# Will this change to a Trainium2 kernel pass its check?

The kernel runs 3 model parts in a row (pe, gru, lumina) on the 8 cores of one Trainium2 chip. It is written with Tile and Bass and kept as a source tree under src/, which a build step joins into one file. The check builds it, runs it in the instruction-level simulator with the race detector on, and compares the outputs with a reference. The source before the change passes.

## The change

~~~diff
--- a/src/pe/attention.py
+++ b/src/pe/attention.py
@@ -2,55 +2,45 @@
 from src.common import attend
 from src.common.warm import warm
 from src.pe import config as c
-from src.pe.qkv import BIAS, count
+from src.pe.qkv import BIAS, count, group
 AF = mybir.ActivationFunctionType
 ALU = mybir.AluOpType
 AX = mybir.AxisListType
 BLOCKS = (0, 256, 512, 768, 1024)
 Q, PER = 256, 5
-PAIRS, THREE = (6, 0, 4), 10
 FLOOR, UNSAFE = 2.0**-60, 2.0**-58
 def head(h):
     return slice(64 * h, 64 * h + 64)
-def group(row):
-    return max(g for g, (at, _) in enumerate(c.GROUPS) if at <= row)
 def pair_of(n):
-    if n < THREE:
-        return (0, 4)[n % 2], n - 2
-    return PAIRS[(n - THREE) % 3], n - 3 if n > THREE else -1
+    return (0, 4)[n % 2]
 def scores(nc, a, t, s, turns, n):
-    b, (pair, before) = n // PER, pair_of(n)
-    units = (2 * group(BLOCKS[b]) + 1, 2 * group(256 * (n % PER)))
-    s.ex.wait(nc.tensor, before + 1)
+    b = n // PER
+    units = (group("Q", BLOCKS[b]), group("K", 256 * (n % PER)))
+    s.ex.wait(nc.tensor, n - 1)
     s.ro.wait(nc.tensor, max(count(turns, "dve", "kq", m) for m in units))
     if n == 0:
         s.ht.wait(nc.tensor, 10)
     if n == 1:
-        s.t1.wait(nc.tensor, max(count(turns, "dve", "kq", m) for m in (2, 4)))
-    if n == THREE:
-        s.t1.wait(nc.tensor, count(turns, "dve", "kq", 5))
-        s.vv.wait(nc.tensor, 5)
+        s.t1.wait(nc.tensor, max(count(turns, "dve", "kq", m) for m in (1, 2)))
     q = slice(BLOCKS[b], BLOCKS[b] + Q)
     for kt in range(2):
         j = 2 * (n % PER) + kt
         for h in range(2):
-            last = nc.tensor.matmul(a.bank(pair + h, Q, at=Q * kt), lhsT=t["K"][head(h), 128 * j : 128 * j + 128], rhs=t["Q"][head(h), q], start=True, stop=True, skip_group_check=True)
+            last = nc.tensor.matmul(a.bank(pair_of(n) + h, Q, at=Q * kt), lhsT=t["K"][head(h), 128 * j : 128 * j + 128], rhs=t["Q"][head(h), q], start=True, stop=True, skip_group_check=True)
     s.st2.up(last)
 def exponentials(nc, a, t, s, n):
-    u = group(BLOCKS[n // PER])
+    u = group("Q", BLOCKS[n // PER]) // 2
     s.bd.wait(nc.scalar, u + 1)
     s.st2.wait(nc.scalar, n + 1)
     s.po.wait(nc.scalar, n - 2)
-    s.ex.up(nc.scalar.activation(t["PT"][:, n % 3, :], a.bank(pair_of(n)[0], 1024), AF.Exp, bias=t["ksm"][:, BIAS + u : BIAS + u + 1], scale=c.SCALE))
+    s.ex.up(nc.scalar.activation(t["PT"][:, n % 3, :], a.bank(pair_of(n), 1024), AF.Exp, bias=t["ksm"][:, BIAS + u : BIAS + u + 1], scale=c.SCALE))
 def weigh(nc, a, t, s, turns, n):
     b = n // PER
     s.ex.wait(nc.tensor, n + 1)
     if n % PER == 0:
         s.nd.wait(nc.tensor, 2 * b - 2)
-    if n == 0:
-        s.nk.wait(nc.tensor, count(turns, "dve", "XY", 4))
-    if n == PER:
-        s.t1.wait(nc.tensor, count(turns, "dve", "kq", 3))
+    if n in (0, PER):
+        s.nk.wait(nc.tensor, count(turns, "dve", "XY", 4 if n == 0 else 1))
     s.vv.wait(nc.tensor, min(n + 1, 5))
     for kt in range(2):
         j = 2 * (n % PER) + kt
@@ -102,17 +92,4 @@
     s.fm.up(v.tensor_reduce(out=t["fm"][0:1, 6:7], in_=a.bank(0, 128, rows=slice(0, 1)), axis=AX.X, op=ALU.min))
     s.fm.wait(v, 7)
     s.fg.up(v.tensor_scalar(t["flag"][:, :], t["fm"][0:1, 6:7], UNSAFE, None, ALU.is_le))
-def programs(nc, a, t, k, s, turns, late):
-    steps = PER * len(BLOCKS)
-    for n in range(2):
-        scores(nc, a, t, s, turns, n)
-    for n in range(steps):
-        if n + 2 < steps:
-            scores(nc, a, t, s, turns, n + 2)
-        exponentials(nc, a, t, s, n)
-        weigh(nc, a, t, s, turns, n)
-        late(n)
-        if n % PER == PER - 1:
-            divide(nc, a, t, k, s, n // PER)
-    report(nc, a, t, s)
 
--- a/src/pe/attention_true_max.py
+++ b/src/pe/attention_true_max.py
@@ -1,7 +1,7 @@
 from concourse import mybir
 from src.common import attend
 from src.pe import config as c
-from src.pe.attention import BLOCKS, PAIRS, PER, Q, head, slots
+from src.pe.attention import BLOCKS, PER, Q, head, pair_of, slots
 AF = mybir.ActivationFunctionType
 CHUNKS = ((0, 512), (512, 512), (1024, 256))
 LABEL = "scores_beyond_the_bound"
@@ -29,7 +29,7 @@
 def block(nc, a, t, b):
     q, bank = slice(BLOCKS[b], BLOCKS[b] + Q), 2 + b % 2
     for n in range(PER):
-        pair = PAIRS[n % 3]
+        pair = pair_of(n)
         for kt in range(2):
             j = 2 * n + kt
             for h in range(2):
--- a/src/pe/config.py
+++ b/src/pe/config.py
@@ -6,5 +6,5 @@
 FIRST = 512
 G, E = 96, 64
 STEPS, SEQ = 6, 16
-GROUPS = ((0, 256), (256, 512), (768, 512))
+GROUPS = {"K": ((0, 256), (256, 512), (768, 512)), "Q": ((0, 512), (512, 256), (768, 512))}
 
--- a/src/pe/front.py
+++ b/src/pe/front.py
@@ -4,15 +4,17 @@
 from src.lumina import load as l_load
 from src.lumina import mod
 from src.pe import attention, attention_true_max, ln_a, load, proj, qkv
-PE = """H6 M H6 T0 H2 T1 H1 T2 B K0 T3 Q0 T4 x0 V0 T5 c0 c1 T6 c2 c3 K1 T7 T8 c4 c5 y0 T9 x1 k0 q0
-        K2 k1 V1 x2 k2"""
-ACT = "T0 T1 W T2 B K0 T3 Q0 T4 V0 T5 c0 c1 T6 c2 c3 K1 T7 T8 c4 c5 T9 K2 V1"
+def names(op, *numbers):
+    return " ".join(f"{op}{n}" for n in numbers)
+LAST = attention.PER * len(attention.BLOCKS)
+PE = """H6 M H6 T0 H2 T1 H1 T2 B K0 T3 T4 x0 V0 Q0 T5 c0 c1 T6 c2 c3 K1 T7 T8 c4 c5 y0 T9 x1 k0 q0 K2 k1 V1 x2 k2
+        s0 V2 s1 s2 w0 V3 s3 w1 s4 w2 V4 s5 w3 s6 w4 Q1 s7 w5 s8 w6 y1 s9 w7 q1 Q2a s10 w8 Q2b s11 w9 s12 w10 y2
+        s13 w11 q2 """ + " ".join(f"s{n + 2} w{n}" for n in range(12, LAST - 2)) + f" w{LAST - 2} w{LAST - 1}"
+ACT = "T0 T1 W T2 B K0 T3 T4 V0 Q0 T5 c0 c1 T6 c2 c3 K1 T7 T8 c4 c5 T9 K2 V1 e0 V2 e1 e2 V3 e3 V4 e4 e5 Q1 e6 e7 e8 e9 Q2 " + names("e", *range(10, LAST))
 DVE = """S0 G0 S1 N0 G1 S2 N1 G2 A W N2 S3 G3 S4 N3 G4 S5 N4 G5 x0 S6 N5 G6 X0 S7 N6 G7 S8 N7 G8 S9 N8 G9 y0 N9
-         x1 Y0 X1 k0 q0 k1 x2 X2 Z0 k2"""
-POOL = "R0 R1 R2 R3 R4 D0 R5 D1 R6 D2 R7 D3 R8 D4 D5 R9"
-LATE = (("V2 Q1a", "V2", ""), ("Q1b V3", "Q1 V3", "y1"), ("y1 V4 q1", "V4", "Y1 q1 Z1"), ("", "", ""), ("Q2a", "", ""),
-        ("Q2b", "Q2", "y2"), ("y2", "", "Y2 Z2"), ("q2", "", "q2"))
-TURNS = Turns(**{e: " ".join([p, *(step[i] for step in LATE)]) for i, (e, p) in enumerate((("pe", PE), ("act", ACT), ("dve", DVE)))})
+         x1 Y0 X1 k0 q0 x2 X2 Z0 k1 k2 d0 y1 Y1 Z1 q1 d1 y2 Y2 Z2 q2 d2 d3 d4"""
+POOL = "R0 R1 R2 R3 R4 D0 R5 D1 R6 D2 R7 D3 R8 R9 D4 D5"
+TURNS = Turns(pe=PE, act=ACT, dve=DVE)
 UNIT = {"K": 0, "Q": 1, "k": 0, "q": 1, "x": 0, "y": 1, "X": 0, "Y": 1}
 def section(tc, a, t, k, ins, stream):
     nc, tk = tc.nc, {}
@@ -34,9 +36,11 @@
             elif op == "c":
                 qkv.table_block(nc, a, t, k, s, i)
             elif op == "V":
-                qkv.values(nc, a, t, s, i)
+                qkv.values(nc, a, t, s, TURNS, i)
             elif op in "KQ":
                 qkv.project(nc, a, t, s, TURNS, m, part)
+            elif op in "sw":
+                (attention.scores if op == "s" else attention.weigh)(nc, a, t, s, TURNS, i)
             else:
                 qkv.rotate(nc, a, t, k, s, TURNS, m)
     def act(order):
@@ -46,11 +50,13 @@
             elif op == "T":
                 ln_a.evacuate(nc, a, t, s, i)
             elif op == "B":
-                ln_a.store_biases(nc, a, t, s, stream, tk)
+                ln_a.store_biases(nc, a, t, s)
             elif op == "c":
                 qkv.store_block(nc, a, t, s, i)
             elif op == "V":
                 qkv.store_values(nc, a, t, s, i)
+            elif op == "e":
+                attention.exponentials(nc, a, t, s, i)
             else:
                 qkv.add_bias(nc, a, t, s, TURNS, 2 * i + UNIT[op])
     def dve(order):
@@ -72,6 +78,8 @@
                 qkv.maximum(nc, a, t, s, TURNS, m)
             elif op == "Z":
                 qkv.bound(nc, t, s, TURNS, i)
+            elif op == "d":
+                attention.divide(nc, a, t, k, s, i)
             else:
                 qkv.combine(nc, a, t, s, TURNS, m)
     def pool(order):
@@ -80,9 +88,6 @@
                 ln_a.rstd(nc, t, k, s, i)
             else:
                 qkv.duplicate(nc, t, s, stream, tk, i)
-    def late(n):
-        for engine, order in zip((pe, act, dve), LATE[n] if n < len(LATE) else ()):
-            engine(order)
     done = {}
     a.used.clear()
     attention_true_max.expect_to_skip(tc)
@@ -91,18 +96,19 @@
         tk.update(load.first(nc, t, ins, stream))
         tk.update(load.second(nc, t, s, ins, stream, tk))
         tk.update(l_load.modulation(nc, t, ins, stream))
+        tk.update(load.rows(nc, t, ins, stream))
         pool(POOL)
         pe(PE)
         mod.silu(nc, a, t, s)
         nc.scalar.preload_act_table_set("natural_log_exp_and_others")
         act(ACT)
         dve(DVE)
-        attention.programs(nc, a, t, k, s, TURNS, late)
+        attention.report(nc, a, t, s)
         s.vv.wait(nc.sync, 5)
         s.ro.wait(nc.sync, 6)
         tk["w_mod"].append(l_load.w_mod(nc, t, ins, stream, 2))
         tk["w_down"] = load.down(nc, t, ins, stream, 1)
-        proj.fold_scale(nc, t, s, stream, tk)
+        proj.fold_scale(nc, t, s, stream, tk, qkv.count(TURNS, "dve", "kq", 4))
         close(nc, a, s, done, "dve act pe pool", [(s.fg, ["flag", "send"])])
     return tk
 
--- a/src/pe/ln_a.py
+++ b/src/pe/ln_a.py
@@ -8,22 +8,20 @@
     s.vec.up(nc.vector.tensor_copy(t["gain"][:, :], t["gb_a"][:, 0, :]))
 def biases(nc, a, t, s, stream, tk):
     pe = nc.tensor
-    for ticket in [tk["gb"][1]] + tk["w"] + [tk["bv"]]:
+    for ticket in [tk["gb"][1]] + tk["w"] + tk["b"]:
         stream.need(pe, ticket)
-    b_a = t["gb_a"][:, 1, :]
+    b_a, one = t["gb_a"][:, 1, :], t["ones"][0:1, 0:1]
     for m in range(2):
         for ch in range(c.K):
-            pe.matmul(a.bank(5, 1, at=m), lhsT=t["wraw"][:, m, ch, :], rhs=b_a[:, ch : ch + 1], start=ch == 0, stop=ch == c.K - 1)
+            pe.matmul(a.bank(5, 1, at=m), lhsT=t["wraw"][:, m, ch, :], rhs=b_a[:, ch : ch + 1], start=ch == 0, stop=False)
+        pe.matmul(a.bank(5, 1, at=m), lhsT=t["braw"][:, m, :], rhs=one, start=False, stop=True)
     row = a.bank(5, 128, rows=slice(0, 1), at=64)
     for ch in range(c.K):
         pe.matmul(row, lhsT=b_a[:, ch : ch + 1], rhs=t["wraw"][:, 2, ch, :], start=ch == 0, stop=False)
-    s.bm.up(pe.matmul(row, lhsT=t["ones"][0:1, 0:1], rhs=t["bvraw"][:, :], start=False, stop=True))
-def store_biases(nc, a, t, s, stream, tk):
-    for ticket in tk["bqk"]:
-        stream.need(nc.scalar, ticket)
+    s.bm.up(pe.matmul(row, lhsT=one, rhs=t["braw"][:, 2, :], start=False, stop=True))
+def store_biases(nc, a, t, s):
     s.bm.wait(nc.scalar, 1)
-    for m in range(2):
-        s.be.up(nc.scalar.activation(t["beff"][:, m : m + 1], a.bank(5, 1, at=m), AF.Identity, bias=t["bqk"][:, m : m + 1]))
+    nc.scalar.copy(t["beff"][:, 0:2], a.bank(5, 2))
     s.be.up(nc.scalar.copy(t["bvrow"][:, :], a.bank(5, 128, rows=slice(0, 1), at=64)))
 def scale_weights(nc, t, s, stream, tk, eng, chunks):
     s.vec.wait(eng, 1)
--- a/src/pe/load.py
+++ b/src/pe/load.py
@@ -16,8 +16,7 @@
         if i in (4, 5):
             k["cs"] += rope.load(stream, sp, ins[("pe_cos", "pe_sin")[i - 4]], t["csrow"], i - 4, ((0, 4), (512, 4), (1024, 2)))
     k["gb"] = [stream.load(act, t["gb_a"][:, j, :], ins[name].rearrange("(p j) -> p j", j=8)) for j, name in enumerate(("pe_g_a", "pe_b_a"))]
-    k["bqk"] = [stream.load(act, t["bqk"][:, j : j + 1], ins[name].rearrange("(p o) -> p o", o=1)) for j, name in enumerate(("pe_b_q", "pe_b_k"))]
-    k["bv"] = stream.load(act, t["bvraw"][:, :], ins["pe_b_v"][:].partition_broadcast(1))
+    k["b"] = [stream.load(act, t["braw"][:, j, :], ins[name][:].partition_broadcast(1)) for j, name in enumerate(("pe_b_q", "pe_b_k", "pe_b_v"))]
     return k
 def own_rows(nc, t, ins, pid):
     g = ins["pe_x"][c.FIRST :, :].rearrange("(t s) d -> t s d", t=c.STEPS)
@@ -27,21 +26,25 @@
         nc.sync.dma_start(out=t["xo_e"][64 * n : 64 * n + 64, :], in_=ins["pe_x"][bass.ds(pid * 64, 64), 512 * n : 512 * n + 512])
 def second(nc, t, s, ins, stream, tk):
     k = {}
-    for ticket in tk["w"] + tk["cs"] + tk["gb"] + tk["bqk"] + [tk["bv"]]:
+    for ticket in tk["w"] + tk["cs"] + tk["gb"] + tk["b"]:
         stream.need(nc.sync, ticket)
     k["vec"] = [stream.load(nc.sync, t["vrow"][row : row + n, :], ins[name].rearrange("(c p) -> c p", p=128)) for name, row, n in VECS]
+    k["ls_a"] = row(nc, t, ins, stream, 0)
     w_o, w_up = (ins[n].rearrange("(c p) n -> p c n", p=128) for n in ("pe_w_o", "pe_w_up"))
     k["w_o"] = [stream.load(nc.sync, t["w_o"][:, 4 * m : 4 * m + 4, :], w_o[:, 4 * m : 4 * m + 4, :]) for m in range(2)]
     for half in range(2):
         k["w_up", half] = [stream.load(nc.sync, t[f"w_up{half}"][:, 2 * m : 2 * m + 2, :], w_up[:, 2 * m : 2 * m + 2, 2048 * half : 2048 * half + 2048]) for m in range(4)]
     k["b_o"] = stream.load(nc.sync, t["b_o"][:, :], ins["pe_b_o"][:].partition_broadcast(1))
-    k["bc"] = [stream.load(nc.sync, t["bc_g"][:, j, :], ins[name][:].partition_broadcast(128)) for j, name in enumerate(BC)]
-    k["bc_e"] = []
+    s.hr.wait(nc.sync, c.TILES)
+    return k
+def row(nc, t, ins, stream, j):
+    return stream.load(nc.sync, t["bc_g"][:, j, :], ins[BC[j]][:].partition_broadcast(128))
+def rows(nc, t, ins, stream):
+    k = {"bc": [row(nc, t, ins, stream, j) for j in (1, 2)], "bc_e": []}
     for n in range(2):
         for ticket in k["bc"]:
             stream.need(nc.sync, ticket)
         k["bc_e"].append(stream.load(nc.sync, t["bc_e"][64 * n : 64 * n + 64, :, :], t["bc_g"][64 * n : 64 * n + 64, 1:3, 512 * n : 512 * n + 512]))
-    s.hr.wait(nc.sync, c.TILES)
     return k
 def down(nc, t, ins, stream, part):
     w = ins["pe_w_down"].rearrange("(c p) n -> p c n", p=128)
--- a/src/pe/plan.py
+++ b/src/pe/plan.py
@@ -15,7 +15,6 @@
     "w_o": ("C", 0, (128, 8, 1024), BF),
     "vec": ("D", 3136, (128, 48), F32),
     "gain": ("D", 3328, (128, 8), F32),
-    "bqk": ("D", 3872, (128, 2), BF),
     "gb_a": ("D", 3424, (128, 2, 8), BF),
     "mv": ("D", 3456, (128, 16, 2), F32),
     "rs": ("D", 3584, (128, 16), F32),
@@ -32,7 +31,7 @@
     "csdup": ("D", 19456, (128, 2, 10, 128), BF),
     "V": ("D", 14336, (128, 10, 192), BF),
     "bvrow": ("D", 18176, (1, 128), BF),
-    "bvraw": ("D", 18432, (1, 128), BF),
+    "braw": ("D", 28672, (1, 3, 128), BF),
     "sq0": ("D", 25600, (128, 512), BF),
     "sq1": ("D", 26624, (128, 512), BF),
     "rope_tmp": ("D", 32768, (128, 2, 512), BF),
--- a/src/pe/proj.py
+++ b/src/pe/proj.py
@@ -7,14 +7,14 @@
     return t["bc_" + own][0 : OWN[own], i + 1 if own == "g" else i, :]
 def place(a, own, n=0):
     return a.bank(n, rows=slice(0, 96)) if own == "g" else a.bank(2)
-def fold_scale(nc, t, s, stream, tk):
-    s.ro.wait(nc.gpsimd, 6)
-    stream.need(nc.gpsimd, tk["bc"][0])
+def fold_scale(nc, t, s, stream, tk, ready):
+    s.ro.wait(nc.gpsimd, ready)
+    stream.need(nc.gpsimd, tk["ls_a"])
     for ch in range(c.K):
         stream.need(nc.gpsimd, tk["w_o"][ch // 4])
         s.wo.up(nc.gpsimd.tensor_tensor(out=t["w_o"][:, ch, :], in0=t["w_o"][:, ch, :], in1=t["bc_g"][:, 0, :], op=ALU.mult))
 def prepare(nc, t, s, stream, tk):
-    for ticket in [tk["b_o"], tk["bc"][0]]:
+    for ticket in (tk["b_o"], tk["ls_a"]):
         stream.need(nc.vector, ticket)
     s.pp.up(nc.vector.tensor_tensor(out=t["lb_o"][:, :], in0=t["bc_g"][0:1, 0, :], in1=t["b_o"][:, :], op=ALU.mult))
 def seed(nc, a, t, k, s):
--- a/src/pe/qkv.py
+++ b/src/pe/qkv.py
@@ -5,13 +5,13 @@
 ALU = mybir.AluOpType
 AX = mybir.AxisListType
 OPS = ("KQ", "kq", "xy", "XY")
-BANK = (2, 3, 2, 3, 2, 7)
-TURN_BANK = (4, 5, 4, 3, 5, 7)
-BEFORE = {2: 0, 3: 1, 4: 2}
-TURN_BEFORE = {2: 0, 4: 1}
+BANK = (2, 3, 2, 6, 2, 7)
+TURN_BANK = (4, 5, 4, 6, 7, 7)
 def unit(m):
-    at, n = c.GROUPS[m // 2]
-    return (0 if m % 2 else 1), at, n, "Q" if m % 2 else "K"
+    name = "Q" if m % 2 else "K"
+    return (0 if m % 2 else 1), *c.GROUPS[name][m // 2], name
+def group(name, row):
+    return 2 * max(g for g, (at, _) in enumerate(c.GROUPS[name]) if at <= row) + (name == "Q")
 def count(turns, engine, ops, m):
     return turns(engine, ops, ops[m % 2], m // 2)
 def duplicate(nc, t, s, stream, tk, x):
@@ -26,7 +26,7 @@
     j, at, w, tile = block(x)
     s.cd.wait(nc.tensor, x + 1)
     s.cs.wait(nc.tensor, x - 1)
-    s.be.wait(nc.tensor, 3)
+    s.be.wait(nc.tensor, 1)
     for n in range(w):
         last = rope.transpose(nc, t["csdup"], j, tile + n, w, n, k.ident, a.bank(4 + x % 2, 128 * w))
     s.ct.up(last)
@@ -38,25 +38,26 @@
     col, at, n, _ = unit(m)
     s.ws.wait(nc.tensor, 8)
     s.ht.wait(nc.tensor, (at + n) // 128)
-    if m in BEFORE:
-        s.nk.wait(nc.tensor, count(turns, "dve", "XY", BEFORE[m]))
-    else:
-        s.vv.wait(nc.tensor, 4 if m == 5 else 0)
+    if m in (2, 4):
+        s.nk.wait(nc.tensor, count(turns, "dve", "XY", m - 2))
+    s.vv.wait(nc.tensor, {3: 5, 5: 4}.get(m, 0))
     for ch in range(4 if part == "b" else 0, 4 if part == "a" else c.K):
         last = nc.tensor.matmul(a.bank(BANK[m], n), lhsT=t["wqkv"][:, col, ch, :], rhs=t["hT"][:, ch, at : at + n], start=ch == 0, stop=ch == c.K - 1, skip_group_check=True)
     if part != "a":
         s.pj.up(last)
 def add_bias(nc, a, t, s, turns, m):
     col, at, n, _ = unit(m)
-    s.be.wait(nc.scalar, 2)
+    s.be.wait(nc.scalar, 1)
     s.pj.wait(nc.scalar, count(turns, "pe", "KQ", m))
     s.qb.up(nc.scalar.activation(t["qk0"][:, col, at : at + n], a.bank(BANK[m], n), AF.Identity, bias=t["beff"][:, col : col + 1]))
 def rotate(nc, a, t, k, s, turns, m):
     col, at, n, _ = unit(m)
     s.qb.wait(nc.tensor, count(turns, "act", "KQ", m))
     s.cs.wait(nc.tensor, 6)
-    if m in TURN_BEFORE:
-        s.t1.wait(nc.tensor, count(turns, "dve", "kq", TURN_BEFORE[m]))
+    if m == 2:
+        s.t1.wait(nc.tensor, count(turns, "dve", "kq", 0))
+    elif m == 4:
+        s.vv.wait(nc.tensor, 2)
     elif m in (3, 5):
         s.nk.wait(nc.tensor, count(turns, "dve", "XY", m))
     s.rt.up(nc.tensor.matmul(a.bank(TURN_BANK[m], n), lhsT=k.rot, rhs=t["qk0"][:, col, at : at + n], start=True, stop=True, skip_group_check=True))
@@ -101,10 +102,12 @@
     step(last)
     step(v.tensor_tensor(out=x[:, LARGER + 2 - n : LARGER + 2], in0=x[:, first : first + n], in1=x[:, OTHER : OTHER + n], op=ALU.max))
     s.bd.up(v.tensor_scalar(x[:, BIAS + u : BIAS + u + 1], x[:, LARGER + 1 : LARGER + 2], x[:, LARGER : LARGER + 1], -c.SCALE * c.HEAD / 2 * MARGIN, ALU.add, ALU.mult))
-def values(nc, a, t, s, v):
+def values(nc, a, t, s, turns, v):
+    if v == 3:
+        s.t1.wait(nc.tensor, count(turns, "dve", "kq", 4))
     s.ws.wait(nc.tensor, 8)
     s.ht.wait(nc.tensor, 2 * v + 2)
-    s.be.wait(nc.tensor, 3)
+    s.be.wait(nc.tensor, 1)
     s.vv.wait(nc.tensor, v - 1)
     for i in range(2):
         ps = a.bank(6 + v % 2, 128, at=128 * i)
~~~

## Review

The diff changes BANK, TURN_BANK, unit and the waits of project, rotate and values in src/pe/qkv.py, and GROUPS in src/pe/config.py, so this read starts from its hunks. Which semaphores do rotate and combine raise or await, and which PSUM banks do they use?

~~~text
$ cat -n src/pe/qkv.py | sed -n '1,80p'
1	from concourse import mybir
2	from src.common import rope
3	from src.pe import config as c
4	AF = mybir.ActivationFunctionType
5	ALU = mybir.AluOpType
6	AX = mybir.AxisListType
7	OPS = ("KQ", "kq", "xy", "XY")
8	BANK = (2, 3, 2, 3, 2, 7)
9	TURN_BANK = (4, 5, 4, 3, 5, 7)
10	BEFORE = {2: 0, 3: 1, 4: 2}
11	TURN_BEFORE = {2: 0, 4: 1}
12	def unit(m):
13	    at, n = c.GROUPS[m // 2]
14	    return (0 if m % 2 else 1), at, n, "Q" if m % 2 else "K"
15	def count(turns, engine, ops, m):
16	    return turns(engine, ops, ops[m % 2], m // 2)
17	def duplicate(nc, t, s, stream, tk, x):
18	    stream.need(nc.gpsimd, tk["cs"][x])
19	    j, _, w, tile = block(x)
20	    for h in range(2):
21	        last = rope.duplicate(nc, t["csrow"], t["csdup"], slice(tile, tile + w), j, h)
22	    s.cd.up(last)
23	def block(x):
24	    return x // 3, *((0, 4, 0), (512, 4, 4), (1024, 2, 8))[x % 3]
25	def table_block(nc, a, t, k, s, x):
26	    j, at, w, tile = block(x)
27	    s.cd.wait(nc.tensor, x + 1)
28	    s.cs.wait(nc.tensor, x - 1)
29	    s.be.wait(nc.tensor, 3)
30	    for n in range(w):
31	        last = rope.transpose(nc, t["csdup"], j, tile + n, w, n, k.ident, a.bank(4 + x % 2, 128 * w))
32	    s.ct.up(last)
33	def store_block(nc, a, t, s, x):
34	    j, at, w, _ = block(x)
35	    s.ct.wait(nc.scalar, x + 1)
36	    s.cs.up(nc.scalar.copy(t[("cosT", "sinT")[j]][:, at : at + 128 * w], a.bank(4 + x % 2, 128 * w)))
37	def project(nc, a, t, s, turns, m, part=""):
38	    col, at, n, _ = unit(m)
39	    s.ws.wait(nc.tensor, 8)
40	    s.ht.wait(nc.tensor, (at + n) // 128)
41	    if m in BEFORE:
42	        s.nk.wait(nc.tensor, count(turns, "dve", "XY", BEFORE[m]))
43	    else:
44	        s.vv.wait(nc.tensor, 4 if m == 5 else 0)
45	    for ch in range(4 if part == "b" else 0, 4 if part == "a" else c.K):
46	        last = nc.tensor.matmul(a.bank(BANK[m], n), lhsT=t["wqkv"][:, col, ch, :], rhs=t["hT"][:, ch, at : at + n], start=ch == 0, stop=ch == c.K - 1, skip_group_check=True)
47	    if part != "a":
48	        s.pj.up(last)
49	def add_bias(nc, a, t, s, turns, m):
50	    col, at, n, _ = unit(m)
51	    s.be.wait(nc.scalar, 2)
52	    s.pj.wait(nc.scalar, count(turns, "pe", "KQ", m))
53	    s.qb.up(nc.scalar.activation(t["qk0"][:, col, at : at + n], a.bank(BANK[m], n), AF.Identity, bias=t["beff"][:, col : col + 1]))
54	def rotate(nc, a, t, k, s, turns, m):
55	    col, at, n, _ = unit(m)
56	    s.qb.wait(nc.tensor, count(turns, "act", "KQ", m))
57	    s.cs.wait(nc.tensor, 6)
58	    if m in TURN_BEFORE:
59	        s.t1.wait(nc.tensor, count(turns, "dve", "kq", TURN_BEFORE[m]))
60	    elif m in (3, 5):
61	        s.nk.wait(nc.tensor, count(turns, "dve", "XY", m))
62	    s.rt.up(nc.tensor.matmul(a.bank(TURN_BANK[m], n), lhsT=k.rot, rhs=t["qk0"][:, col, at : at + n], start=True, stop=True, skip_group_check=True))
63	def combine(nc, a, t, s, turns, m):
64	    col, at, n, name = unit(m)
65	    cols, turn = slice(at, at + n), count(turns, "dve", "kq", m)
66	    q, tmp = t["qk0"][:, col, cols], t["rope_tmp"][:, m % 2, 0:n]
67	    s.cs.wait(nc.vector, 6)
68	    s.rt.wait(nc.vector, count(turns, "pe", "kq", m))
69	    s.t1.up(nc.vector.tensor_tensor(out=tmp, in0=a.bank(TURN_BANK[m], n), in1=t["sinT"][:, cols], op=ALU.mult))
70	    s.qc.up(nc.vector.tensor_tensor(out=q, in0=q, in1=t["cosT"][:, cols], op=ALU.mult))
71	    s.qc.wait(nc.vector, turn)
72	    s.ro.up(nc.vector.tensor_tensor(out=t[name][:, cols], in0=q, in1=tmp, op=ALU.add))
73	MARGIN = 1 + 1 / 64
74	K_ALL, Q_UNITS, OTHER, BIAS, LARGER = 3, 4, 8, 11, 14
75	def square(nc, t, s, turns, m):
76	    col, at, n, _ = unit(m)
77	    q = t["qk0"][:, col, at : at + n]
78	    s.qb.wait(nc.vector, count(turns, "act", "KQ", m))
79	    if m > 1:
80	        s.nr.wait(nc.vector, count(turns, "pe", "xy", m - 2))
~~~

The lines gave banks 2, 3, 7 and 4, 5 plus the waits on nk, vv and t1, with ro raised at line 72, but stop inside square. The diff changes values' signature and its waits below line 104. Which banks and scratch do the norms use, which columns does bound read, and what do values and store_values await?

~~~text
$ cat -n src/pe/qkv.py | sed -n '73,130p'
73	MARGIN = 1 + 1 / 64
74	K_ALL, Q_UNITS, OTHER, BIAS, LARGER = 3, 4, 8, 11, 14
75	def square(nc, t, s, turns, m):
76	    col, at, n, _ = unit(m)
77	    q = t["qk0"][:, col, at : at + n]
78	    s.qb.wait(nc.vector, count(turns, "act", "KQ", m))
79	    if m > 1:
80	        s.nr.wait(nc.vector, count(turns, "pe", "xy", m - 2))
81	    s.sq.up(nc.vector.tensor_tensor(out=t[f"sq{m % 2}"][:, 0:n], in0=q, in1=q, op=ALU.mult))
82	def norms(nc, a, t, k, s, turns, m):
83	    n = unit(m)[2]
84	    s.sq.wait(nc.tensor, count(turns, "dve", "xy", m))
85	    s.nr.up(nc.tensor.matmul(a.bank(BANK[m], n), lhsT=k.head_mean, rhs=t[f"sq{m % 2}"][:, 0:n], start=True, stop=True, skip_group_check=True))
86	def maximum(nc, a, t, s, turns, m):
87	    n, at = unit(m)[2], (Q_UNITS if m % 2 else 0) + m // 2
88	    s.nr.wait(nc.vector, count(turns, "pe", "xy", m))
89	    s.nk.up(nc.vector.tensor_reduce(out=t["ksm"][:, at : at + 1], in_=a.bank(BANK[m], n), axis=AX.X, op=ALU.max))
90	def bound(nc, t, s, turns, u):
91	    v, x = nc.vector, t["ksm"]
92	    s.nk.wait(v, count(turns, "dve", "XY", 2 * u + 1))
93	    step = lambda inst: s.kb.wait(v, s.kb.up(inst))
94	    first = K_ALL if u == 0 else Q_UNITS + u
95	    n = Q_UNITS + u + 1 - first
96	    if u == 0:
97	        s.nk.wait(v, max(count(turns, "dve", "XY", m) for m in (0, 2, 4)))
98	        step(v.tensor_reduce(out=x[:, K_ALL : K_ALL + 1], in_=x[:, 0:3], axis=AX.X, op=ALU.max))
99	    for h in range(2):
100	        last = v.tensor_copy(x[64 * h : 64 * h + 64, OTHER : OTHER + n], x[64 - 64 * h : 128 - 64 * h, first : first + n])
101	    step(last)
102	    step(v.tensor_tensor(out=x[:, LARGER + 2 - n : LARGER + 2], in0=x[:, first : first + n], in1=x[:, OTHER : OTHER + n], op=ALU.max))
103	    s.bd.up(v.tensor_scalar(x[:, BIAS + u : BIAS + u + 1], x[:, LARGER + 1 : LARGER + 2], x[:, LARGER : LARGER + 1], -c.SCALE * c.HEAD / 2 * MARGIN, ALU.add, ALU.mult))
104	def values(nc, a, t, s, v):
105	    s.ws.wait(nc.tensor, 8)
106	    s.ht.wait(nc.tensor, 2 * v + 2)
107	    s.be.wait(nc.tensor, 3)
108	    s.vv.wait(nc.tensor, v - 1)
109	    for i in range(2):
110	        ps = a.bank(6 + v % 2, 128, at=128 * i)
111	        for ch in range(c.K):
112	            nc.tensor.matmul(ps, lhsT=t["hT"][:, ch, 128 * (2 * v + i) : 128 * (2 * v + i) + 128], rhs=t["wqkv"][:, 2, ch, :], start=ch == 0, stop=False)
113	        last = nc.tensor.matmul(ps, lhsT=t["ones"][0:1, :], rhs=t["bvrow"][:, :], start=False, stop=True)
114	    s.pv.up(last)
115	def store_values(nc, a, t, s, v):
116	    s.pv.wait(nc.scalar, v + 1)
117	    out = t["V"][:, 2 * v : 2 * v + 2, :].rearrange("p n (x d) -> p n x d", x=3)[:, :, 0::2, :]
118	    s.vv.up(nc.scalar.copy(out, a.bank(6 + v % 2, 256).rearrange("p (n x d) -> p n x d", n=2, x=2)))
~~~

The lines showed values writing bank 6 + v % 2 after vv of v - 1, and norms writing BANK[m] after sq. The diff rebuilds the order strings of src/pe/front.py around them. What are the dispatch loops of the engines and the old LATE order?

~~~text
$ cat -n src/pe/front.py | sed -n '1,80p'
1	from src.common.sems import Sems, close
2	from src.common.turns import Turns, steps
3	from src.common.warm import warm
4	from src.lumina import load as l_load
5	from src.lumina import mod
6	from src.pe import attention, attention_true_max, ln_a, load, proj, qkv
7	PE = """H6 M H6 T0 H2 T1 H1 T2 B K0 T3 Q0 T4 x0 V0 T5 c0 c1 T6 c2 c3 K1 T7 T8 c4 c5 y0 T9 x1 k0 q0
8	        K2 k1 V1 x2 k2"""
9	ACT = "T0 T1 W T2 B K0 T3 Q0 T4 V0 T5 c0 c1 T6 c2 c3 K1 T7 T8 c4 c5 T9 K2 V1"
10	DVE = """S0 G0 S1 N0 G1 S2 N1 G2 A W N2 S3 G3 S4 N3 G4 S5 N4 G5 x0 S6 N5 G6 X0 S7 N6 G7 S8 N7 G8 S9 N8 G9 y0 N9
11	         x1 Y0 X1 k0 q0 k1 x2 X2 Z0 k2"""
12	POOL = "R0 R1 R2 R3 R4 D0 R5 D1 R6 D2 R7 D3 R8 D4 D5 R9"
13	LATE = (("V2 Q1a", "V2", ""), ("Q1b V3", "Q1 V3", "y1"), ("y1 V4 q1", "V4", "Y1 q1 Z1"), ("", "", ""), ("Q2a", "", ""),
14	        ("Q2b", "Q2", "y2"), ("y2", "", "Y2 Z2"), ("q2", "", "q2"))
15	TURNS = Turns(**{e: " ".join([p, *(step[i] for step in LATE)]) for i, (e, p) in enumerate((("pe", PE), ("act", ACT), ("dve", DVE)))})
16	UNIT = {"K": 0, "Q": 1, "k": 0, "q": 1, "x": 0, "y": 1, "X": 0, "Y": 1}
17	def section(tc, a, t, k, ins, stream):
18	    nc, tk = tc.nc, {}
19	    s = Sems(tc, "pf", own="ws fg fin", pe="bm tr ct pj rt nr pv st2 po fl qt", act="be ht cs qb vv ex ln qs",
20	             dve="vec st ag hr t1 qc ro sq nk kb bd cl fm rc nd", pool="ve rs wo cd")
21	    def pe(order):
22	        for op, i, part in steps(order):
23	            m = 2 * i + UNIT.get(op, 0)
24	            if op == "M":
25	                mod.turn_cond(nc, a, t, k, s, stream, tk)
26	            elif op == "T":
27	                ln_a.transpose(nc, a, t, k, s, i)
28	            elif op == "B":
29	                ln_a.biases(nc, a, t, s, stream, tk)
30	            elif op == "H":
31	                warm(nc, a, t, i, 7)
32	            elif op in "xy":
33	                qkv.norms(nc, a, t, k, s, TURNS, m)
34	            elif op == "c":
35	                qkv.table_block(nc, a, t, k, s, i)
36	            elif op == "V":
37	                qkv.values(nc, a, t, s, i)
38	            elif op in "KQ":
39	                qkv.project(nc, a, t, s, TURNS, m, part)
40	            else:
41	                qkv.rotate(nc, a, t, k, s, TURNS, m)
42	    def act(order):
43	        for op, i, _ in steps(order):
44	            if op == "W":
45	                ln_a.scale_weights(nc, t, s, stream, tk, nc.scalar, range(4))
46	            elif op == "T":
47	                ln_a.evacuate(nc, a, t, s, i)
48	            elif op == "B":
49	                ln_a.store_biases(nc, a, t, s, stream, tk)
50	            elif op == "c":
51	                qkv.store_block(nc, a, t, s, i)
52	            elif op == "V":
53	                qkv.store_values(nc, a, t, s, i)
54	            else:
55	                qkv.add_bias(nc, a, t, s, TURNS, 2 * i + UNIT[op])
56	    def dve(order):
57	        for op, i, _ in steps(order):
58	            m = 2 * i + UNIT.get(op, 0)
59	            if op == "S":
60	                ln_a.stats(nc, t, s, stream, tk, i)
61	            elif op == "G":
62	                ln_a.aggregate(nc, t, s, i)
63	            elif op == "N":
64	                ln_a.normalize(nc, t, s, i)
65	            elif op == "A":
66	                ln_a.gain(nc, t, s, stream, tk)
67	            elif op == "W":
68	                ln_a.scale_weights(nc, t, s, stream, tk, nc.vector, range(4, 8))
69	            elif op in "xy":
70	                qkv.square(nc, t, s, TURNS, m)
71	            elif op in "XY":
72	                qkv.maximum(nc, a, t, s, TURNS, m)
73	            elif op == "Z":
74	                qkv.bound(nc, t, s, TURNS, i)
75	            else:
76	                qkv.combine(nc, a, t, s, TURNS, m)
77	    def pool(order):
78	        for op, i, _ in steps(order):
79	            if op == "R":
80	                ln_a.rstd(nc, t, k, s, i)
~~~

The loops dispatch by letter, and pe(PE) runs in full before act and dve, as line 100 onwards of the diff keeps. The hazards are divide emitting work for other engines after their orders end, accumulator banks, dropped semaphores and tile bytes. Which engines, banks and semaphores do weigh, divide and report in src/pe/attention.py use?

~~~text
$ cat -n src/pe/attention.py | sed -n '46,118p'
46	    b = n // PER
47	    s.ex.wait(nc.tensor, n + 1)
48	    if n % PER == 0:
49	        s.nd.wait(nc.tensor, 2 * b - 2)
50	    if n == 0:
51	        s.nk.wait(nc.tensor, count(turns, "dve", "XY", 4))
52	    if n == PER:
53	        s.t1.wait(nc.tensor, count(turns, "dve", "kq", 3))
54	    s.vv.wait(nc.tensor, min(n + 1, 5))
55	    for kt in range(2):
56	        j = 2 * (n % PER) + kt
57	        for h in range(2):
58	            last = nc.tensor.matmul(a.bank(2 + b % 2, Q, at=Q * h), lhsT=t["V"][:, j, 64 * h : 64 * h + 128], rhs=t["PT"][:, n % 3, 512 * h + Q * kt : 512 * h + Q * kt + Q],
59	                                    start=j == 0 and h == 0, stop=j == c.TILES - 1, skip_group_check=True)
60	    s.po.up(last)
61	def slots(t, b, h):
62	    at = BLOCKS[b]
63	    if at < c.FIRST:
64	        return t["send"][head(h), at // 64 : at // 64 + 4, c.G :], lambda x: x.rearrange("p (r i) -> p r i", r=4)
65	    step = (at - c.FIRST) // 128
66	    out = t["send"][head(h), :, 0 : c.G].rearrange("p r (t i) -> p t r i", t=6)[:, step : step + 2, :, :]
67	    return out, lambda x: x.rearrange("p (t r i) -> p t r i", t=2, r=8)
68	def divide(nc, a, t, k, s, b):
69	    v, bank, last = nc.vector, 2 + b % 2, b + 1 == len(BLOCKS)
70	    s.po.wait(v, PER * b + PER)
71	    cl, rc = t["cl"][:, b % 2, :], t["rc"][:, b % 2, :]
72	    for h in range(2):
73	        s.cl.up(v.tensor_scalar(cl[head(h)], a.bank(bank, Q, rows=head(1 - h), at=Q * h), FLOOR, None, ALU.max))
74	    s.cl.wait(v, 2 * b + 2)
75	    s.fm.up(v.tensor_reduce(out=t["fm"][:, b : b + 1], in_=cl, axis=AX.X, op=ALU.min))
76	    if last:
77	        s.cl.wait(nc.scalar, 2 * b + 2)
78	        s.rc.wait(nc.scalar, b - 1)
79	        s.nd.wait(nc.scalar, 2 * b - 2)
80	        s.ln.wait(nc.scalar, s.ln.up(attend.log_sums(nc, cl, rc)))
81	        s.ln.up(attend.inverse(nc, rc))
82	        cross_minimum(nc, a, t, k, s)
83	        s.ln.wait(v, 2)
84	    else:
85	        s.rc.up(v.reciprocal(rc, cl))
86	        s.rc.wait(v, b + 1)
87	    for h in range(2):
88	        out, cut = slots(t, b, h)
89	        s.nd.up(attend.weigh(nc, out, cut(a.bank(bank, Q, rows=head(h), at=Q * h)), cut(rc[head(h)])))
90	def cross_minimum(nc, a, t, k, s):
91	    v = nc.vector
92	    s.fm.wait(v, 5)
93	    s.fm.up(v.tensor_reduce(out=t["fm"][:, 5:6], in_=t["fm"][:, 0:5], axis=AX.X, op=ALU.min))
94	    warm(nc, a, t, 5)
95	    s.fm.wait(nc.tensor, 6)
96	    s.ex.wait(nc.tensor, PER * len(BLOCKS))
97	    s.fl.up(nc.tensor.matmul(a.bank(0, 128, rows=slice(0, 1)), lhsT=t["fm"][:, 5:6], rhs=k.ident32[:, :], start=True, stop=True))
98	    warm(nc, a, t, 4)
99	def report(nc, a, t, s):
100	    v = nc.vector
101	    s.fl.wait(v, 1)
102	    s.fm.up(v.tensor_reduce(out=t["fm"][0:1, 6:7], in_=a.bank(0, 128, rows=slice(0, 1)), axis=AX.X, op=ALU.min))
103	    s.fm.wait(v, 7)
104	    s.fg.up(v.tensor_scalar(t["flag"][:, :], t["fm"][0:1, 6:7], UNSAFE, None, ALU.is_le))
105	def programs(nc, a, t, k, s, turns, late):
106	    steps = PER * len(BLOCKS)
107	    for n in range(2):
108	        scores(nc, a, t, s, turns, n)
109	    for n in range(steps):
110	        if n + 2 < steps:
111	            scores(nc, a, t, s, turns, n + 2)
112	        exponentials(nc, a, t, s, n)
113	        weigh(nc, a, t, s, turns, n)
114	        late(n)
115	        if n % PER == PER - 1:
116	            divide(nc, a, t, k, s, n // PER)
117	    report(nc, a, t, s)
~~~

divide stays on the vector engine except at block 4, where its ACT and PE work follows e24 and w24, so emission order closes; weigh uses bank 2 + b % 2. The tile bytes are open. The diff adds braw at D 28672 in src/pe/plan.py and places Q1 behind w4 and Q2 behind w7 in the PE order. Who lies at those offsets?

~~~text
$ cat -n src/pe/plan.py | sed -n '1,80p'
1	from src.common.arena import BF, F32, I32
2	PLAN = {
3	    "x": ("A", 0, (128, 10, 1024), BF),
4	    "hT": ("A", 20480, (128, 8, 1280), BF),
5	    "wraw": ("A", 40960, (128, 3, 8, 128), BF),
6	    "wqkv": ("A", 47104, (128, 3, 8, 128), BF),
7	    "hrow0": ("A", 53248, (128, 1024), BF),
8	    "hrow1": ("A", 55296, (128, 1024), BF),
9	    "hrow2": ("D", 30720, (128, 1024), BF),
10	    "qk0": ("A", 57344, (128, 2, 1280), BF),
11	    "csrow": ("A", 62464, (128, 2, 10, 32), BF),
12	    "w_down": ("A", 0, (128, 32, 1024), BF),
13	    "w_up0": ("B", 0, (128, 8, 2048), BF),
14	    "w_up1": ("B", 32768, (128, 8, 2048), BF),
15	    "w_o": ("C", 0, (128, 8, 1024), BF),
16	    "vec": ("D", 3136, (128, 48), F32),
17	    "gain": ("D", 3328, (128, 8), F32),
18	    "bqk": ("D", 3872, (128, 2), BF),
19	    "gb_a": ("D", 3424, (128, 2, 8), BF),
20	    "mv": ("D", 3456, (128, 16, 2), F32),
21	    "rs": ("D", 3584, (128, 16), F32),
22	    "beff": ("D", 3648, (128, 4), F32),
23	    "raw": ("D", 3680, (128, 2, 12), F32),
24	    "ksm": ("D", 3360, (128, 16), F32),
25	    "fm": ("D", 3808, (128, 8), F32),
26	    "flag": ("D", 3840, (1, 1), I32),
27	    "fmx": ("D", 2912, (128, 2, 3), F32),
28	    "cosT": ("D", 4096, (128, 1280), BF),
29	    "sinT": ("D", 6656, (128, 1280), BF),
30	    "Q": ("D", 9216, (128, 1280), BF),
31	    "K": ("D", 11776, (128, 1280), BF),
32	    "csdup": ("D", 19456, (128, 2, 10, 128), BF),
33	    "V": ("D", 14336, (128, 10, 192), BF),
34	    "bvrow": ("D", 18176, (1, 128), BF),
35	    "bvraw": ("D", 18432, (1, 128), BF),
36	    "sq0": ("D", 25600, (128, 512), BF),
37	    "sq1": ("D", 26624, (128, 512), BF),
38	    "rope_tmp": ("D", 32768, (128, 2, 512), BF),
39	    "PT": ("D", 19456, (128, 3, 1024), BF),
40	    "nmx": ("D", 27648, (128, 10, 2), BF),
41	    "nmT": ("D", 28160, (128, 256), BF),
42	    "rc": ("D", 30720, (128, 2, 256), F32),
43	    "cl": ("D", 61440, (128, 2, 256), F32),
44	    "send": ("D", 34816, (128, 8, 160), BF),
45	    "recv": ("D", 37376, (128, 8, 160), BF),
46	    "xo_g": ("D", 39936, (96, 1024), BF),
47	    "xo_e": ("D", 41984, (128, 512), BF),
48	    "bc_g": ("D", 43008, (128, 3, 1024), BF),
49	    "b_o": ("D", 49152, (1, 1024), BF),
50	    "bc_e": ("D", 53248, (128, 2, 512), BF),
51	    "xb_g": ("D", 55296, (96, 1024), F32),
52	    "xb_e": ("D", 59392, (128, 512), F32),
53	    "h2T": ("D", 61440, (128, 8, 160), BF),
54	    "ones": ("D", 64000, (128, 128), BF),
55	    "vrow": ("D", 64256, (48, 128), BF),
56	    "hid": ("D", 4096, (128, 32, 160), BF),
57	    "lb_o": ("D", 19456, (1, 1024), BF),
58	    "bb_g": ("D", 19456, (96, 1024), F32),
59	    "bb_e": ("D", 23552, (128, 512), F32),
60	    "h2_g": ("D", 25600, (96, 1024), BF),
61	    "h2_e": ("D", 27648, (128, 512), BF),
62	    "y_g": ("D", 28672, (96, 1024), BF),
63	    "y_e": ("D", 30720, (128, 512), BF),
64	}
~~~

In src/pe/plan.py braw would fill D 28672 to 29440, after nmT ends at 28672 and before hrow2 and rc at 30720; bc_g starts at 43008. Those lines do not show other plans. Which tiles elsewhere in src/ lie in these regions, and who reads the tickets bc, bqk and bv or the removed names?

~~~text
$ grep -rnE '\("[A-D]", (2[4-9]|3[0-9]|4[0-9]|5[0-9])[0-9]{3},|"bc"|"bqk"|"bv"|bvraw|GROUPS|THREE|PAIRS|store_biases|fold_scale|attention\.programs|hr\.wait|ls_a"|def steps|braw' src
src/pe/proj.py:10:def fold_scale(nc, t, s, stream, tk):
src/pe/proj.py:12:    stream.need(nc.gpsimd, tk["bc"][0])
src/pe/proj.py:17:    for ticket in [tk["b_o"], tk["bc"][0]]:
src/pe/config.py:9:GROUPS = ((0, 256), (256, 512), (768, 512))
src/pe/front.py:49:                ln_a.store_biases(nc, a, t, s, stream, tk)
src/pe/front.py:100:        attention.programs(nc, a, t, k, s, TURNS, late)
src/pe/front.py:105:        proj.fold_scale(nc, t, s, stream, tk)
src/pe/attention_true_max.py:4:from src.pe.attention import BLOCKS, PAIRS, PER, Q, head, slots
src/pe/attention_true_max.py:32:        pair = PAIRS[n % 3]
src/pe/plan.py:5:    "wraw": ("A", 40960, (128, 3, 8, 128), BF),
src/pe/plan.py:6:    "wqkv": ("A", 47104, (128, 3, 8, 128), BF),
src/pe/plan.py:7:    "hrow0": ("A", 53248, (128, 1024), BF),
src/pe/plan.py:8:    "hrow1": ("A", 55296, (128, 1024), BF),
src/pe/plan.py:9:    "hrow2": ("D", 30720, (128, 1024), BF),
src/pe/plan.py:10:    "qk0": ("A", 57344, (128, 2, 1280), BF),
src/pe/plan.py:14:    "w_up1": ("B", 32768, (128, 8, 2048), BF),
src/pe/plan.py:18:    "bqk": ("D", 3872, (128, 2), BF),
src/pe/plan.py:35:    "bvraw": ("D", 18432, (1, 128), BF),
src/pe/plan.py:36:    "sq0": ("D", 25600, (128, 512), BF),
src/pe/plan.py:37:    "sq1": ("D", 26624, (128, 512), BF),
src/pe/plan.py:38:    "rope_tmp": ("D", 32768, (128, 2, 512), BF),
src/pe/plan.py:40:    "nmx": ("D", 27648, (128, 10, 2), BF),
src/pe/plan.py:41:    "nmT": ("D", 28160, (128, 256), BF),
src/pe/plan.py:42:    "rc": ("D", 30720, (128, 2, 256), F32),
src/pe/plan.py:44:    "send": ("D", 34816, (128, 8, 160), BF),
src/pe/plan.py:45:    "recv": ("D", 37376, (128, 8, 160), BF),
src/pe/plan.py:46:    "xo_g": ("D", 39936, (96, 1024), BF),
src/pe/plan.py:47:    "xo_e": ("D", 41984, (128, 512), BF),
src/pe/plan.py:48:    "bc_g": ("D", 43008, (128, 3, 1024), BF),
src/pe/plan.py:49:    "b_o": ("D", 49152, (1, 1024), BF),
src/pe/plan.py:50:    "bc_e": ("D", 53248, (128, 2, 512), BF),
src/pe/plan.py:51:    "xb_g": ("D", 55296, (96, 1024), F32),
src/pe/plan.py:52:    "xb_e": ("D", 59392, (128, 512), F32),
src/pe/plan.py:60:    "h2_g": ("D", 25600, (96, 1024), BF),
src/pe/plan.py:61:    "h2_e": ("D", 27648, (128, 512), BF),
src/pe/plan.py:62:    "y_g": ("D", 28672, (96, 1024), BF),
src/pe/plan.py:63:    "y_e": ("D", 30720, (128, 512), BF),
src/pe/ln_m.py:52:    s.hr.wait(nc.tensor, ORDER[own])
src/pe/ln_a.py:11:    for ticket in [tk["gb"][1]] + tk["w"] + [tk["bv"]]:
src/pe/ln_a.py:20:    s.bm.up(pe.matmul(row, lhsT=t["ones"][0:1, 0:1], rhs=t["bvraw"][:, :], start=False, stop=True))
(96 lines in all)
~~~

No other plan line printed lies at 28672 to 30720 besides y_g, but 40 of 96 lines were shown. The combine lines 69 to 72 use rope_tmp half m % 2, and the new order puts k1 directly before k2, both even. Does the detector order two instructions of one engine by program order, or only by semaphores?

~~~text
$ grep -rnE '[Ss]ame.engine|WAR\b|write.after.read|in.order|pipelin|[Rr]ace.detect' docs
(library or docs, not printed)
~~~

The search pointed to docs/trainium-docs/engines/02-vector-engine.md lines 313 to 354, which discuss visibility between consecutive vector instructions, held instructions and a hang the detector reports. Does that page make k1's last read of rope_tmp and k2's first write a reported pair, and how does it define a hang?

~~~text
$ cat -n docs/trainium-docs/engines/02-vector-engine.md | sed -n '313,366p'
(library or docs, not printed)
~~~

The page warns that on trn2, in the default relaxed ordering mode, the drain does not make a read after a write safe between two consecutive vector ops with no semaphore, and a hang needs two SBUF inputs in different quadrants, which combine lines 69 to 72 lack; it did not settle write after read. Which library lines give the race detector's rule for same-engine write after read?

~~~text
$ grep -rnE '\bWAR\b|write.after.read|[Ww]rite-after-read|same[- _]engine|RAW\b.*race|program.order.*(race|engine)|in-order.*engine|anti.?depend' lib/concourse
(library or docs, not printed)
~~~

The library search pointed to lib/concourse/tile_autobufs.py lines 838, 2894 and 3142, whose one-line mentions name write-after-read edges but do not state the detector's rule for one engine. The k1 then k2 reuse of rope_tmp half 0 stays open. Which docs lines say how unwaited write-after-read or write-after-write on one engine is judged?

~~~text
$ grep -rnE '\bWAR\b|\bWAW\b|[Ww]rite[- ]after[- ](read|write)|race detector (reports|treats|counts|takes|orders|does not)|detector.*(same|one) (engine|queue)|(same|one) engine.*(detector|semaphore)' docs
(library or docs, not printed)
~~~

The docs lines did not give the detector's rule for write after read on one engine, so rope_tmp stays open. Other hazards remain: a wait for be 3 or ticket bc 2 elsewhere, two-digit names such as s10 in the order parser, and other plans at braw's bytes. Does src/ hold any such line?

~~~text
$ grep -rnE '\.be\.wait|\.ro\.wait|"bc"\]|"bc_e"\]|"(bqk|bv)"\]|findall|finditer|fullmatch|re\.match|isdigit|int\([a-z]|\("D", (19|2[0-9])[0-9]{3},|[^a-z]hr\.(wait|up)|turn_cond|bank\([0-9]\)|bank\(3' src
src/pe/proj.py:9:    return a.bank(n, rows=slice(0, 96)) if own == "g" else a.bank(2)
src/pe/proj.py:11:    s.ro.wait(nc.gpsimd, 6)
src/pe/proj.py:12:    stream.need(nc.gpsimd, tk["bc"][0])
src/pe/proj.py:17:    for ticket in [tk["b_o"], tk["bc"][0]]:
src/pe/front.py:25:                mod.turn_cond(nc, a, t, k, s, stream, tk)
src/pe/front.py:102:        s.ro.wait(nc.sync, 6)
src/pe/plan.py:32:    "csdup": ("D", 19456, (128, 2, 10, 128), BF),
src/pe/plan.py:36:    "sq0": ("D", 25600, (128, 512), BF),
src/pe/plan.py:37:    "sq1": ("D", 26624, (128, 512), BF),
src/pe/plan.py:39:    "PT": ("D", 19456, (128, 3, 1024), BF),
src/pe/plan.py:40:    "nmx": ("D", 27648, (128, 10, 2), BF),
src/pe/plan.py:41:    "nmT": ("D", 28160, (128, 256), BF),
src/pe/plan.py:57:    "lb_o": ("D", 19456, (1, 1024), BF),
src/pe/plan.py:58:    "bb_g": ("D", 19456, (96, 1024), F32),
src/pe/plan.py:59:    "bb_e": ("D", 23552, (128, 512), F32),
src/pe/plan.py:60:    "h2_g": ("D", 25600, (96, 1024), BF),
src/pe/plan.py:61:    "h2_e": ("D", 27648, (128, 512), BF),
src/pe/plan.py:62:    "y_g": ("D", 28672, (96, 1024), BF),
src/pe/ln_m.py:34:    s.fm.up(norm.fold_mix(nc, a.bank(3, 2), k.mix2, mv(t, "e")))
src/pe/ln_m.py:37:    s.fo.up(nc.vector.tensor_copy(mv(t, "e"), a.bank(3, 2)))
src/pe/ln_m.py:49:    s.hr.up(norm.normalize(nc, t["h2_" + own][:, :], t["xb_" + own][:, :], mv(t, own)[:, 0:1], rs(t, own)))
src/pe/ln_m.py:52:    s.hr.wait(nc.tensor, ORDER[own])
src/pe/ln_a.py:11:    for ticket in [tk["gb"][1]] + tk["w"] + [tk["bv"]]:
src/pe/ln_a.py:22:    for ticket in tk["bqk"]:
src/pe/ln_a.py:26:        s.be.up(nc.scalar.activation(t["beff"][:, m : m + 1], a.bank(5, 1, at=m), AF.Identity, bias=t["bqk"][:, m : m + 1]))
src/pe/ln_a.py:52:    s.hr.up(norm.normalize(nc, t[f"hrow{i % 3}"][:, :], t["x"][:, i, :], t["mv"][:, i, 0:1], t["rs"][:, i : i + 1]))
src/pe/ln_a.py:54:    s.hr.wait(nc.tensor, i + 1)
src/pe/attention.py:25:    s.ro.wait(nc.tensor, max(count(turns, "dve", "kq", m) for m in units))
src/pe/load.py:19:    k["bqk"] = [stream.load(act, t["bqk"][:, j : j + 1], ins[name].rearrange("(p o) -> p o", o=1)) for j, name in enumerate(("pe_b_q", "pe_b_k"))]
src/pe/load.py:20:    k["bv"] = stream.load(act, t["bvraw"][:, :], ins["pe_b_v"][:].partition_broadcast(1))
src/pe/load.py:30:    for ticket in tk["w"] + tk["cs"] + tk["gb"] + tk["bqk"] + [tk["bv"]]:
src/pe/load.py:38:    k["bc"] = [stream.load(nc.sync, t["bc_g"][:, j, :], ins[name][:].partition_broadcast(128)) for j, name in enumerate(BC)]
src/pe/load.py:39:    k["bc_e"] = []
src/pe/load.py:41:        for ticket in k["bc"]:
src/pe/load.py:43:        k["bc_e"].append(stream.load(nc.sync, t["bc_e"][64 * n : 64 * n + 64, :, :], t["bc_g"][64 * n : 64 * n + 64, 1:3, 512 * n : 512 * n + 512]))
src/pe/load.py:44:    s.hr.wait(nc.sync, c.TILES)
src/pe/qkv.py:29:    s.be.wait(nc.tensor, 3)
src/pe/qkv.py:51:    s.be.wait(nc.scalar, 2)
src/pe/qkv.py:107:    s.be.wait(nc.tensor, 3)
src/gru/drive.py:57:    nc.tensor.matmul(a.bank(3, 128), lhsT=part[:, 0:128], rhs=k.ident, start=start, stop=stop, skip_group_check=True)
(58 lines in all)
~~~

No other be wait, no other bc ticket reader appeared in the lines shown, though 18 lines were cut and the order parser did not appear. The heaviest open question remains k1's add reading rope_tmp half 0 while k2's multiply writes it. Do library lines naming races state whether one engine's program order alone suffices?

~~~text
$ grep -rnE 'race.?detector.*(order|engine|read|writ|wait|flag|report|pair|see)|(order|engine|read|writ|wait|overlap).*race.?detector|detect_race.*(engine|order)|unordered.*(read|write)|DataRace|RaceError' lib/concourse
(library or docs, not printed)
~~~

The lines printed name lib/concourse/race_detector.py but do not state how it judges write after read on one engine, so that rule is open; the order parser, the LayerNorm transpose banks and tiles of other plans stayed unread. The old order put waits between reuses of a rope_tmp half, the new order leaves only k2's own waits, on cs and rt, between k1's add and k2's multiply, and neither is raised by that add. Does the detector report k1's add against k2's multiply?

## Verdict

1. The change merges attention into fixed engine orders, moves Q1, q1 and k2 to other banks, loads biases as braw and moves k1's combine behind Z0. 2. Banks: V1 is stored before k2 uses bank 7 (vv 2), V3 awaits k2's t1, Q2 awaits vv 4; Q1 uses bank 6 after vv 5; weigh 0 and 5 await nk for banks 2 and 3. These close. 3. Divide (attention.py:68-89) leaves the vector engine only at block 4, after e24 and w24; walking the orders found no cycle. 4. PT (plan.py:39) ends at 25600, where sq0 begins, so late squares do not meet it. braw at 28672 meets no live tile in the printed plan; other plans were not read. 5. rope_tmp (plan.py:38) has two halves, chosen by m % 2 (qkv.py:66). Before, q0's qc wait stood between k0 and k1, and X2 and Z0, with bound's kb waits (line 93), between k1 and k2. Now k2 directly follows k1, both even. k1's qc wait precedes its add, which reads half 0; k2's multiply then writes half 0 after waiting for rt, which PE raises without awaiting k1's ro. No wait covers that add's completion. 6. Whether program order suffices for write after read was not found. The two halves suggest that it likely does not. This open hazard weighs most: likely a data race.

Forecast: data race.

## The check

~~~text
tile_stack_pe_gru_lumina.py: 50 modules, 2186 lines
E   concourse.bass_interp.WorkerRaceCondition: Worker process crashed during simulation: 1 (exit code 1), 2 (exit code 1), 3 (exit code 1), 4 (exit code 1), 5 (exit code 1), 6 (exit code 1), 7 (exit code 1), 8 (exit code 1)
E   Worker 1 raised bass_rust.RaceCondition: Single-core race (core 0)
E   WRITE(timed_kernel/rope_tmp_140) without proper synchronization with prior op READ(timed_kernel/rope_tmp_140) which is DVE instruction #90, but this WRITE is only synchronized with DVE instructions through #89.
E   Prior Instruction I-1301 : DVE TensorTensor wait:S[dve_5]>=3 out=[dt.bfloat16@timed_kernel/K_133_set+256:[[1280, 128], [1, 512]]] in=[dt.bfloat16@timed_kernel/qk0_113_set+1536:[[2560, 128], [1, 512]], dt.bfloat16@timed_kernel/rope_tmp_140_set:[[1024, 128], [1, 512]]] op=AluOpType.add  update:S[dve_6]++1 layer=timed_kernel
E   Current Instruction I-1303 : DVE TensorTensor wait:S[pe_4]>=4 out=[dt.bfloat16@timed_kernel/rope_tmp_140_set:[[1024, 128], [1, 512]]] in=[dt.float32@banks67_set+512:[[1024, 128], [1, 512]], dt.bfloat16@timed_kernel/sinT_131_set+768:[[1280, 128], [1, 512]]] op=AluOpType.mult  update:S[dve_4]++1 layer=timed_kernel
E   Prior READ AP: PhysicalAccessPattern(ap=[[1024, 128], [1, 512]], offset=0, dtype=dt.bfloat16, dynamic_ap_info=None, memref='timed_kernel/rope_tmp_140', memsetref='timed_kernel/rope_tmp_140_set', shape_register=None, bass_ap=None)
E   Current WRITE AP: PhysicalAccessPattern(ap=[[1024, 128], [1, 512]], offset=0, dtype=dt.bfloat16, dynamic_ap_info=None, memref='timed_kernel/rope_tmp_140', memsetref='timed_kernel/rope_tmp_140_set', shape_register=None, bass_ap=None)
E   Shadow view of prior READ:479
E   Shadow view of current WRITE:479
E   Prior Instruction Traceback:
E     File "test_sim_stack_pe_gru_lumina.py", line 1161, in test_tile_stack_pe_gru_lumina
E       _rtest()
E     File "test_sim_stack_pe_gru_lumina.py", line 867, in test_tile_stack_pe_gru_lumina
E       _ret = tile_stack_pe_gru_lumina_kernel(tc, ins, outs)
E     File "src/main.py:8, in tile_stack_pe_gru_lumina_kernel
E       schedule__run(tc, ins, outs)
E     File "src/schedule.py:40, in schedule__run
E       tk, pid = common_exchange__scatter(tc, [(t["recv"][:, :, :], t["send"][:, :, :])], body=before_mix)
E     File "src/common/exchange.py:6, in common_exchange__scatter
E       made = body()
E     File "src/schedule.py:34, in before_mix
E       tk = pe_front__section(tc, a, t, k, ins, stream)
E     File "src/pe/front.py:105, in pe_front__section
E       dve(pe_front__DVE)
E     File "src/pe/front.py:84, in dve
E       pe_qkv__combine(nc, a, t, s, pe_front__TURNS, m)
E     File "src/pe/qkv.py:73, in pe_qkv__combine
E       s.ro.up(nc.vector.tensor_tensor(out=t[name][:, cols], in0=q, in1=tmp, op=pe_qkv__ALU.add))
E   Current Instruction Traceback:
E     File "test_sim_stack_pe_gru_lumina.py", line 1161, in test_tile_stack_pe_gru_lumina
E       _rtest()
E     File "test_sim_stack_pe_gru_lumina.py", line 867, in test_tile_stack_pe_gru_lumina
E       _ret = tile_stack_pe_gru_lumina_kernel(tc, ins, outs)
E     File "src/main.py:8, in tile_stack_pe_gru_lumina_kernel
E       schedule__run(tc, ins, outs)
E     File "src/schedule.py:40, in schedule__run
E       tk, pid = common_exchange__scatter(tc, [(t["recv"][:, :, :], t["send"][:, :, :])], body=before_mix)
E     File "src/common/exchange.py:6, in common_exchange__scatter
E       made = body()
E     File "src/schedule.py:34, in before_mix
...
E     File "src/pe/qkv.py:70, in pe_qkv__combine
E       s.t1.up(nc.vector.tensor_tensor(out=tmp, in0=a.bank(pe_qkv__TURN_BANK[m], n), in1=t["sinT"][:, cols], op=pe_qkv__ALU.mult))
E   caused by RuntimeError: in instruction I-1303: OpDebugInfo(OpDebugInfoData { op_name: None, tensorizer_id: None, filename: Some("tile_stack_pe_gru_lumina.py"), lineno: Some(1381), bass_funcname: Some("pe_qkv__combine"), kernel_name: Some("test_tile_stack_pe_gru_lumina:timed_kernel"), 
E   (The other workers' errors are in this exception's `raised`, and on stderr.)
1 failed
~~~

## Finding the cause

The run answered yes: the detector named k2's multiply writing rope_tmp over k1's add, synchronized through vector instruction 89 while the add is 90. A half chosen by the combine's place in the order would separate neighbours. Does Turns count k and q together, so that turn alternates along the DVE order?

~~~text
$ cat -n src/common/turns.py | sed -n '1,40p'
1	def steps(program):
2	    for step in program.split():
3	        part = step[-1] if step[-1] in "ab" and len(step) > 1 else ""
4	        yield step[0], int(step[1 : len(step) - len(part)] or 0), part
5	class Turns:
6	    def __init__(self, **programs):
7	        self.programs = {e: list(steps(p)) for e, p in programs.items()}
8	    def __call__(self, engine, ops, op, number):
9	        n = 0
10	        for o, i, part in self.programs[engine]:
11	            if o in ops and part != "a":
12	                n += 1
13	                if (o, i) == (op, number):
14	                    return n
15	        raise KeyError((engine, op, number))
~~~

Turns lines 10 to 14 count k and q together in program order, so the changed DVE order k0 q0 k1 k2 q1 q2 gives turns 1 to 6, and steps on line 4 parses two-digit numbers, which closes that hazard. Does selecting the rope_tmp half by turn remove the reported pair without adding a wait?

The message names k2's multiply writing rope_tmp half 0 while k1's add, vector instruction 90, may still read it; the write is ordered only after instruction 89, k1's in-place multiply, through k1's qc wait. combine takes the half by m % 2, and both m = 2 and m = 4 are even. The source order placed x2, X2 and Z0 between k1 and k2, whose waits ended the add. The changed DVE line in src/pe/front.py puts k1 k2 side by side, and k2's own wait, rt at 4, says nothing of ro. With the half taken by turn, neighbouring combines alternate; the qc wait of the combine between two users of a half comes after the first user's add in the engine's order and so ends it.

~~~diff
--- a/src/pe/qkv.py
+++ b/src/pe/qkv.py
@@ -64,7 +64,7 @@
 def combine(nc, a, t, s, turns, m):
     col, at, n, name = unit(m)
     cols, turn = slice(at, at + n), count(turns, "dve", "kq", m)
-    q, tmp = t["qk0"][:, col, cols], t["rope_tmp"][:, m % 2, 0:n]
+    q, tmp = t["qk0"][:, col, cols], t["rope_tmp"][:, turn % 2, 0:n]
     s.cs.wait(nc.vector, 6)
     s.rt.wait(nc.vector, count(turns, "pe", "kq", m))
     s.t1.up(nc.vector.tensor_tensor(out=tmp, in0=a.bank(TURN_BANK[m], n), in1=t["sinT"][:, cols], op=ALU.mult))
~~~

The build likely succeeds, since no wait or instruction is added. The rope_tmp race should vanish because turns 3 and 4 use different halves. The check likely passes, though a second race hidden behind the first cannot be excluded.

~~~text
tile_stack_pe_gru_lumina.py: 50 modules, 2186 lines
Relative error of output 0 in the simulator: 3.135e-03
Relative error of output 1 in the simulator: 4.560e-03
Relative error of output 2 in the simulator: 5.020e-03
1 passed
~~~

## Why

In src/pe/qkv.py, combine picked a half of rope_tmp by m % 2, so k1 (m = 2) and k2 (m = 4) shared half 0. The old DVE order in src/pe/front.py had x2, X2 and Z0 between them; the changed order puts k2 directly behind k1. k1's qc wait precedes its add, and k2's multiply waits on rt, so neither covers that add. The run raised RaceCondition: the multiply's write was synchronized through DVE instruction 89 only, while the add's read was 90. Choosing the half by turn % 2, the only edit, made the check pass.

In these runs, reuse of a rope_tmp half held where, between the last read and the next write, the vector engine waited on one of its own instructions issued after that read, and failed where k2 followed k1 without such a wait.

Read before the verdict: src/pe/qkv.py:1-80, src/pe/qkv.py:73-130, src/pe/front.py:1-80, src/pe/attention.py:46-118, src/pe/plan.py:1-80, docs/trainium-docs/engines/02-vector-engine.md:313-366.
